# Will this change to a Trainium2 kernel pass its check?

The kernel runs 3 model parts in a row (whispe, codegen350, persimmon) on the 8 cores of one Trainium2 chip. It is written with Tile and Bass and kept as a source tree under src/, which a build step joins into one file. The check builds it, runs it in the instruction-level simulator with the race detector on, and compares the outputs with a reference. The source before the change passes.

## The change

~~~diff
--- a/src/codegen350/tables.py
+++ b/src/codegen350/tables.py
@@ -3,7 +3,7 @@
 def pe_turn(k):
     k.pe.wait_ge(k.s["ln_ea"], 1)
     k.pe.wait_ge(k.s["ln_eb"], 1)
-    k.pe.wait_ge(k.s["c_load"], 16 * 15)
+    k.pe.wait_ge(k.s["c_angle"], 32)
     out = k.bank[2][:].bitcast(BF)
     for i, name in enumerate(("cos", "sin")):
         for m in range(4):
--- a/src/common/consts.py
+++ b/src/common/consts.py
@@ -2,26 +2,35 @@
 from src.common.types import ALU, AX
 NEG = -(2.0 ** 100)
 EARLY = 4
-SEMS = ("c_pool", "c_early", "c_load", "c_vec", "c_vec2", "c_sel")
+LOADED = 16 * (len(VECTORS) - EARLY + 4)
+BANK = 6
+SEMS = ("c_pool", "c_early", "c_load", "c_angle", "c_cols", "c_vec", "c_vec2", "c_sel")
 IDENT, FILLED, SHAPED = 2, 12, 19
+def _row(k, queue, dst, name, sem):
+    queue.dma_start(dst, k.ins[name].rearrange("(o n) -> o n", o=1)).then_inc(k.s[sem], 16)
 def _vector(k, queue, name, parts, cols, first, sem):
-    src = k.ins[name].rearrange("(h p k) -> p h k", h=parts, p=128)
-    dst = k.t["vb"][:, first:first + parts * cols].rearrange("p (h k) -> p h k", h=parts)
-    queue.dma_start(dst, src).then_inc(k.s[sem], 16)
-def _row(k, queue, dst, name, sem):
-    queue.dma_start(k.t[dst][:], k.ins[name].rearrange("(o n) -> o n", o=1)).then_inc(k.s[sem], 16)
+    _row(k, queue, k.t["vrow"][:, 128 * first:128 * (first + parts * cols)], name, sem)
 def act_early(k):
     for v in VECTORS[:EARLY]:
         _vector(k, k.act, *v, "c_early")
-    _row(k, k.act, "bv", "whispe_b_v", "c_early")
+    _row(k, k.act, k.t["bv"][:], "whispe_b_v", "c_early")
 def sp_late(k):
     for v in VECTORS[EARLY:]:
         _vector(k, k.sp, *v, "c_load")
     for dst, name in (("bo", "whispe_b_o"), ("bd1", "whispe_b_down"), ("bd2", "codegen350_b_down"), ("bd3", "persimmon_b_down")):
-        _row(k, k.sp, dst, name, "c_load")
+        _row(k, k.sp, k.t[dst][:], name, "c_load")
+def sp_angles(k):
     for name in ("cos", "sin"):
-        k.sp.dma_start(k.t[name][:], k.ins["codegen350_" + name].rearrange("(p m) d -> p m d", p=128)).then_inc(k.s["c_load"], 16)
-LOADED = 16 * (len(VECTORS) - EARLY + 6)
+        k.sp.dma_start(k.t[name][:], k.ins["codegen350_" + name].rearrange("(p m) d -> p m d", p=128)).then_inc(k.s["c_angle"], 16)
+def pe_columns(k, late):
+    k.pe.wait_ge(k.s["c_load" if late else "c_early"], LOADED if late else 16 * (EARLY + 1))
+    for name, parts, cols, first in VECTORS[EARLY:] if late else VECTORS[:EARLY]:
+        for h in range(parts):
+            row = k.t["vrow"][:, 128 * (first + h * cols):128 * (first + h * cols + cols)]
+            for j in range(cols):
+                at = first + h * cols + j
+                mm = k.pe.matmul(k.bank[BANK][:, at:at + 1], row[:, j::cols], k.t["ones"][0:1, 0:1], start=True, stop=True)
+    mm.then_inc(k.s["c_cols"], 1)
 def pool_ident(k):
     s = k.s["c_pool"]
     k.pool.memset(k.t["ident"][:], 1.0).then_inc(s, 1)
@@ -45,11 +54,12 @@
     k.pool.affine_select(t["spread"][:, :, 0], t["spread"][:, :, 0], [[0, 2], [-1, 16], [0, 2]], ALU.is_equal, 0.0, base=0, channel_multiplier=1).then_inc(s, 1)
     k.pool.affine_select(t["spread"][:, :, 1], t["spread"][:, :, 1], [[0, 2], [0, 16], [0, 2]], ALU.is_equal, 0.0, base=-16, channel_multiplier=1).then_inc(s, 1)
 def dve_early(k):
-    k.dve.wait_ge(k.s["c_early"], 16 * (EARLY + 1))
-    k.dve.tensor_copy(k.t["vf"][:, 0:18], k.t["vb"][:, 0:18]).then_inc(k.s["c_vec"], 1)
-def pool_late(k):
-    k.pool.wait_ge(k.s["c_load"], LOADED)
-    k.pool.tensor_copy(k.t["vf"][:, 18:98], k.t["vb"][:, 18:98]).then_inc(k.s["c_vec2"], 1)
+    k.dve.wait_ge(k.s["c_cols"], 1)
+    k.dve.tensor_copy(k.t["vf"][:, 0:18], k.bank[BANK][:, 0:18]).then_inc(k.s["c_vec"], 1)
+    k.dve.tensor_copy(k.t["vb"][:], k.bank[BANK][:, 8:16]).then_inc(k.s["c_vec"], 1)
+def dve_late(k):
+    k.dve.wait_ge(k.s["c_cols"], 2)
+    k.dve.tensor_copy(k.t["vf"][:, 18:98], k.bank[BANK][:, 18:98]).then_inc(k.s["c_vec2"], 1)
 def dve_sel(k):
     k.dve.wait_ge(k.s["c_pool"], FILLED + 1)
     with k.nc.allow_low_precision("sums of one 1 and zeros"):
--- a/src/common/plan.py
+++ b/src/common/plan.py
@@ -1,4 +1,4 @@
-from src.common.arena import CONST, END, RING, Place
+from src.common.arena import CONST, END, RING, B, Place
 from src.common.types import BF, F32, KB
 _C = CONST
 PLACES = {
@@ -11,7 +11,8 @@
     "maskT": Place(_C + 1440, (128, 128), BF),
     "swap": Place(_C + 1696, (128, 64, 2), BF),
     "spread": Place(_C + 1952, (128, 2, 2, 16, 2), BF),
-    "vb": Place(_C + 2208, (128, 104), BF),
+    "vb": Place(_C + 2208, (128, 8), BF),
+    "vrow": Place(B + 19 * KB, (1, 98 * 128), BF, "start", "norm1"),
     "vf": Place(_C + 2432, (128, 104), F32),
     "bv": Place(_C + 2880, (1, 128), BF),
     "hello": Place(_C + 3456, (128, 8, 16), BF),
--- a/src/common/stream.py
+++ b/src/common/stream.py
@@ -16,11 +16,11 @@
                 at += out[name].bytes
         assert at <= WEIGHTS + SLOT * (n % SLOTS + 1), n
     return out
-def issue(k, loads, n, queue=None):
-    load, queue = loads[n], queue or k.sp
+def issue(k, loads, n):
+    load = loads[n]
     for name, value in load.credit:
-        queue.wait_ge(k.s[name], value)
+        k.sp.wait_ge(k.s[name], value)
     for name, to, source, pattern, sizes, cut, _ in load.parts:
         view = k.ins[source].rearrange(pattern, **sizes)
-        queue.dma_start(k.t[name][to], view[cut]).then_inc(k.s[f"w{n % SLOTS}"], 16)
+        k.sp.dma_start(k.t[name][to], view[cut]).then_inc(k.s[f"w{n % SLOTS}"], 16)
 
--- a/src/schedule/first.py
+++ b/src/schedule/first.py
@@ -15,12 +15,16 @@
 from src.whispe import outproj as o1
 from src.whispe import qkv as q1
 def sp(k, loads):
-    for m in range(6):
+    for m in (0, 1, 2, 3):
         n1.sp_tokens(k, m)
+    stream.issue(k, loads, 0)
+    for m in (4, 5):
+        n1.sp_tokens(k, m)
+    consts.sp_late(k)
     for n in (1, 2, 3, 4):
         stream.issue(k, loads, n)
+    consts.sp_angles(k)
     o1.sp_own_rows(k)
-    consts.sp_late(k)
     for n in range(5, 15):
         stream.issue(k, loads, n)
 def pool(k):
@@ -30,7 +34,6 @@
     for m in range(6):
         n1.pool_rstd(k, m)
     consts.pool_shape(k)
-    consts.pool_late(k)
     for g in (0, 1):
         o1.pool_deal(k, g)
     for g in (0, 1):
@@ -54,16 +57,17 @@
 def dve(k):
     q1.dve_pads(k)
     n1.dve_moments(k, 0)
+    consts.dve_early(k)
     n1.dve_moments(k, 1)
     n1.dve_scale(k, 0)
     n1.dve_moments(k, 2)
     n1.dve_moments(k, 3)
     n1.lift(k, 1)
-    consts.dve_early(k)
     fold.dve(k)
+    n1.lift(k, 3)
     n1.dve_moments(k, 4)
-    n1.lift(k, 3)
     n1.dve_moments(k, 5)
+    consts.dve_late(k)
     consts.dve_sel(k)
     n1.dve_scale(k, 5)
     q1.dve_values(k, 0)
@@ -101,15 +105,14 @@
     a2.dve(k)
     for q in (6, 7):
         mlp.dve_part(k, q, m2.PIECES[q][1][1])
-def act(k, loads):
-    stream.issue(k, loads, 0, k.act)
+def act(k):
     consts.act_early(k)
     n1.act_scale(k, 1)
     n1.lift(k, 0)
     n1.act_scale(k, 2)
+    n1.act_scale(k, 3)
     n1.lift(k, 2)
     fold.act(k)
-    n1.act_scale(k, 3)
     n1.act_scale(k, 4)
     q1.act_evacuate(k, 0)
     n1.lift(k, 4)
@@ -146,19 +149,19 @@
         mlp.act_part(k, q, m2.PIECES[q][1][0])
 def pe(k):
     k.pe.wait_ge(k.s["c_pool"], 12)
-    warm.pe(k, 8, 2)
-    n1.pe_turn(k, 0)
-    warm.pe(k, 3, 2)
-    n1.pe_turn(k, 1)
-    warm.pe(k, 3, 2)
+    consts.pe_columns(k, late=False)
+    for m in (0, 1, 2):
+        n1.pe_turn(k, m)
+    consts.pe_columns(k, late=True)
+    warm.pe(k, 4, 2)
+    n1.pe_turn(k, 3)
     fold.pe(k)
-    n1.pe_turn(k, 2)
-    warm.pe(k, 3, 2)
-    n1.pe_turn(k, 3)
+    warm.pe(k, 2, 2)
     q1.pe(k, 0)
     n1.pe_turn(k, 4)
     q1.pe_values(k, 0)
     n1.pe_turn(k, 5)
+    k.pe.wait_ge(k.s["c_vec2"], 1)
     q1.pe(k, 1)
     q1.pe_values(k, 1)
     warm.pe(k, 6, 0)
@@ -235,7 +238,7 @@
 def emit(k, loads):
     sp(k, loads)
     pool(k)
-    act(k, loads)
+    act(k)
     dve(k)
     pe(k)
     end(k, "end1")
--- a/src/whispe/fold.py
+++ b/src/whispe/fold.py
@@ -8,16 +8,15 @@
     for c in range(8):
         k.dve.tensor_scalar_mul(k.t["wf1"][:, :, c], k.t["wqkv1"][:, :, c], k.t["vf"][:, g + c:g + c + 1]).then_inc(k.s["q1_wf"], 1)
 def pe(k):
-    w, b, bank = k.t["wqkv1"], COL["whispe_b_a"], k.bank[7]
+    w, bank = k.t["wqkv1"], k.bank[7]
     k.pe.wait_ge(k.s["w0"], 48)
-    k.pe.wait_ge(k.s["c_early"], 16 * 5)
+    k.pe.wait_ge(k.s["c_vec"], 2)
     for i in (0, 1):
         for c in range(8):
-            k.pe.matmul(bank[:, i:i + 1], w[:, i, c], k.t["vb"][:, b + c:b + c + 1], start=c == 0, stop=c == 7)
-    k.pe.wait_ge(k.s["c_pool"], 12)
+            k.pe.matmul(bank[:, i:i + 1], w[:, i, c], k.t["vb"][:, c:c + 1], start=c == 0, stop=c == 7)
     k.pe.matmul(bank[0:1, 128:256], k.t["ones"][0:1, 0:1], k.t["bv"][:], start=True, stop=False)
     for c in range(8):
-        mm = k.pe.matmul(bank[0:1, 128:256], k.t["vb"][:, b + c:b + c + 1], w[:, 2, c], start=False, stop=c == 7)
+        mm = k.pe.matmul(bank[0:1, 128:256], k.t["vb"][:, c:c + 1], w[:, 2, c], start=False, stop=c == 7)
     mm.then_inc(k.s["q1_fs"], 1)
 def act(k):
     vf, bank = k.t["vf"], k.bank[7]
--- a/src/whispe/outproj.py
+++ b/src/whispe/outproj.py
@@ -17,7 +17,6 @@
     r = slice(*ROWS[g])
     if g == 0:
         k.pe.wait_ge(k.s["xo"], 48)
-        k.pe.wait_ge(k.s["c_load"], 16 * 15)
         k.pe.wait_ge(k.s["a1_mx"], 24)
     else:
         k.pe.wait_ge(k.s["a1_ex"], 18)
--- a/src/whispe/qkv.py
+++ b/src/whispe/qkv.py
@@ -30,6 +30,8 @@
     mm.then_inc(k.s["q1_mm"], 1)
 def act_evacuate(k, g):
     a, b = GROUPS[g]
+    if g == 0:
+        k.act.wait_ge(k.s["q1_fb"], 3)
     for i, n in enumerate("qk"):
         k.act.wait_ge(k.s["q1_mm"], 3 * g + i + 1)
         bank = k.bank[2 + 3 * g + i]
~~~

## Review

No result stands before this one. The change moves the constant vectors from a strided DMA to a row load plus PE column matmuls into bank 6. What do the current lines of src/common/consts.py set for loads, semaphores and engine turns?

~~~text
$ cat -n src/common/consts.py | sed -n '1,70p'
1	from src.common.plan import VECTORS
2	from src.common.types import ALU, AX
3	NEG = -(2.0 ** 100)
4	EARLY = 4
5	SEMS = ("c_pool", "c_early", "c_load", "c_vec", "c_vec2", "c_sel")
6	IDENT, FILLED, SHAPED = 2, 12, 19
7	def _vector(k, queue, name, parts, cols, first, sem):
8	    src = k.ins[name].rearrange("(h p k) -> p h k", h=parts, p=128)
9	    dst = k.t["vb"][:, first:first + parts * cols].rearrange("p (h k) -> p h k", h=parts)
10	    queue.dma_start(dst, src).then_inc(k.s[sem], 16)
11	def _row(k, queue, dst, name, sem):
12	    queue.dma_start(k.t[dst][:], k.ins[name].rearrange("(o n) -> o n", o=1)).then_inc(k.s[sem], 16)
13	def act_early(k):
14	    for v in VECTORS[:EARLY]:
15	        _vector(k, k.act, *v, "c_early")
16	    _row(k, k.act, "bv", "whispe_b_v", "c_early")
17	def sp_late(k):
18	    for v in VECTORS[EARLY:]:
19	        _vector(k, k.sp, *v, "c_load")
20	    for dst, name in (("bo", "whispe_b_o"), ("bd1", "whispe_b_down"), ("bd2", "codegen350_b_down"), ("bd3", "persimmon_b_down")):
21	        _row(k, k.sp, dst, name, "c_load")
22	    for name in ("cos", "sin"):
23	        k.sp.dma_start(k.t[name][:], k.ins["codegen350_" + name].rearrange("(p m) d -> p m d", p=128)).then_inc(k.s["c_load"], 16)
24	LOADED = 16 * (len(VECTORS) - EARLY + 6)
25	def pool_ident(k):
26	    s = k.s["c_pool"]
27	    k.pool.memset(k.t["ident"][:], 1.0).then_inc(s, 1)
28	    k.pool.wait_ge(s, 1)
29	    k.pool.affine_select(k.t["ident"][:], k.t["ident"][:], [[-1, 128]], ALU.is_equal, 0.0, base=0, channel_multiplier=1).then_inc(s, 1)
30	def pool_fill(k):
31	    t, s = k.t, k.s["c_pool"]
32	    for name, value in (("half", -0.5), ("ones", 1.0), ("sel", 0.0), ("seltmp", 1.0), ("mask", 0.0), ("maskT", 0.0), ("spread", 1.0)):
33	        k.pool.memset(t[name][:], value).then_inc(s, 1)
34	    k.pool.memset(t["swap"][:, :, 0], -1.0).then_inc(s, 1)
35	    k.pool.memset(t["swap"][:, :, 1], 1.0).then_inc(s, 1)
36	    k.pool.memset(t["cosT"][:], 1.0).then_inc(s, 1)
37	def pool_shape(k):
38	    t, s = k.t, k.s["c_pool"]
39	    k.pool.wait_ge(s, FILLED)
40	    k.pool.affine_select(t["seltmp"][:], t["seltmp"][:], [[1, 16], [16, 8]], ALU.is_equal, 0.0, base=0, channel_multiplier=-1).then_inc(s, 1)
41	    for name, sign in (("mask", 1), ("maskT", -1)):
42	        k.pool.affine_select(t[name][:], t[name][:], [[-sign, 128]], ALU.is_ge, NEG, base=0, channel_multiplier=sign).then_inc(s, 1)
43	    for e in (0, 1):
44	        k.pool.affine_select(t["swap"][:, :, e], t["swap"][:, :, e], [[-2, 64]], ALU.is_equal, 0.0, base=e - 1, channel_multiplier=1).then_inc(s, 1)
45	    k.pool.affine_select(t["spread"][:, :, 0], t["spread"][:, :, 0], [[0, 2], [-1, 16], [0, 2]], ALU.is_equal, 0.0, base=0, channel_multiplier=1).then_inc(s, 1)
46	    k.pool.affine_select(t["spread"][:, :, 1], t["spread"][:, :, 1], [[0, 2], [0, 16], [0, 2]], ALU.is_equal, 0.0, base=-16, channel_multiplier=1).then_inc(s, 1)
47	def dve_early(k):
48	    k.dve.wait_ge(k.s["c_early"], 16 * (EARLY + 1))
49	    k.dve.tensor_copy(k.t["vf"][:, 0:18], k.t["vb"][:, 0:18]).then_inc(k.s["c_vec"], 1)
50	def pool_late(k):
51	    k.pool.wait_ge(k.s["c_load"], LOADED)
52	    k.pool.tensor_copy(k.t["vf"][:, 18:98], k.t["vb"][:, 18:98]).then_inc(k.s["c_vec2"], 1)
53	def dve_sel(k):
54	    k.dve.wait_ge(k.s["c_pool"], FILLED + 1)
55	    with k.nc.allow_low_precision("sums of one 1 and zeros"):
56	        k.dve.tensor_reduce(k.t["sel"][:, 80:96], k.t["seltmp"][:], AX.X, ALU.add).then_inc(k.s["c_sel"], 1)
~~~

The first read concerns consts.py. This one asks in which order the engines run their turns in src/schedule/first.py, and what stands ahead of the moved lines on each engine.

~~~text
$ cat -n src/schedule/first.py | sed -n '1,80p'
1	from src.codegen350 import attention as a2
2	from src.codegen350 import finish as f2
3	from src.codegen350 import mlp as m2
4	from src.codegen350 import qkv as q2
5	from src.codegen350 import tables as tb
6	from src.common import consts, exchange, mlp, stream, warm
7	from src.common import ownnorm as own
8	from src.common import softmax as sm
9	from src.schedule.common import HAND2, end
10	from src.whispe import attention as a1
11	from src.whispe import finish as f1
12	from src.whispe import fold
13	from src.whispe import mlp as m1
14	from src.whispe import norm_in as n1
15	from src.whispe import outproj as o1
16	from src.whispe import qkv as q1
17	def sp(k, loads):
18	    for m in range(6):
19	        n1.sp_tokens(k, m)
20	    for n in (1, 2, 3, 4):
21	        stream.issue(k, loads, n)
22	    o1.sp_own_rows(k)
23	    consts.sp_late(k)
24	    for n in range(5, 15):
25	        stream.issue(k, loads, n)
26	def pool(k):
27	    consts.pool_ident(k)
28	    consts.pool_fill(k)
29	    exchange.hello(k)
30	    for m in range(6):
31	        n1.pool_rstd(k, m)
32	    consts.pool_shape(k)
33	    consts.pool_late(k)
34	    for g in (0, 1):
35	        o1.pool_deal(k, g)
36	    for g in (0, 1):
37	        own.pool_rstd(k, o1.NORM[g])
38	        if g:
39	            k.pool.wait_ge(k.s["r_e20b"], 16)
40	            own.pool_gather(k, o1.NORM[1], "e21", "hall11")
41	        else:
42	            own.pool_gather_halves(k, o1.NORM[0], "e20", "hall10")
43	    for q in range(4):
44	        mlp.pool_part(k, q, f"e3{q}", f"land1{q}")
45	    own.pool_rstd(k, HAND2)
46	    own.pool_gather_halves(k, HAND2, "e4", "hall2")
47	    k.pool.wait_ge(k.s["r_e4b"], 16)
48	    for q in (4, 5):
49	        mlp.pool_part(k, q, f"e3{q}", f"land1{q}")
50	    for g in (0, 1):
51	        f1.pool_collect(k, g)
52	    for q in (6, 7):
53	        mlp.pool_part(k, q, f"e5{m2.PIECES[q][0]}", f"land2{m2.PIECES[q][0]}")
54	def dve(k):
55	    q1.dve_pads(k)
56	    n1.dve_moments(k, 0)
57	    n1.dve_moments(k, 1)
58	    n1.dve_scale(k, 0)
59	    n1.dve_moments(k, 2)
60	    n1.dve_moments(k, 3)
61	    n1.lift(k, 1)
62	    consts.dve_early(k)
63	    fold.dve(k)
64	    n1.dve_moments(k, 4)
65	    n1.lift(k, 3)
66	    n1.dve_moments(k, 5)
67	    consts.dve_sel(k)
68	    n1.dve_scale(k, 5)
69	    q1.dve_values(k, 0)
70	    n1.lift(k, 5)
71	    q1.dve_values(k, 1)
72	    a1.dve(k)
73	    u0, u1 = o1.NORM
74	    own.dve_stats(k, u0)
75	    own.dve_moments(k, u0)
76	    own.dve_scale(k, u0)
77	    own.dve_lift(k, u0)
78	    o1.dve_low(k, 0)
79	    own.dve_stats(k, u1)
80	    own.dve_moments(k, u1)
~~~

consts.py printed the old loads: VECTORS into vb, then vf by dve_early and pool_late; first.py printed the orders of sp, pool and dve, with pool_late ahead of pool_deal. Hazards so far: vrow sharing bytes, bank 6 shared with lifts, c_load readers left without waits, cyclic waits. What VECTORS, columns and placements does src/common/plan.py set?

~~~text
$ cat -n src/common/plan.py | sed -n '1,80p'
1	from src.common.arena import CONST, END, RING, Place
2	from src.common.types import BF, F32, KB
3	_C = CONST
4	PLACES = {
5	    "ident": Place(_C, (128, 128), BF),
6	    "ones": Place(_C + 256, (128, 128), BF),
7	    "sel": Place(_C + 512, (128, 176), BF),
8	    "seltmp": Place(_C + 896, (128, 16, 8), BF),
9	    "half": Place(_C + 1152, (128, 8), F32),
10	    "mask": Place(_C + 1184, (128, 128), BF),
11	    "maskT": Place(_C + 1440, (128, 128), BF),
12	    "swap": Place(_C + 1696, (128, 64, 2), BF),
13	    "spread": Place(_C + 1952, (128, 2, 2, 16, 2), BF),
14	    "vb": Place(_C + 2208, (128, 104), BF),
15	    "vf": Place(_C + 2432, (128, 104), F32),
16	    "bv": Place(_C + 2880, (1, 128), BF),
17	    "hello": Place(_C + 3456, (128, 8, 16), BF),
18	    "cos": Place(_C + 3136, (128, 4, 16), BF),
19	    "sin": Place(_C + 3264, (128, 4, 16), BF),
20	    "bo": Place(_C + 4 * KB, (1, 1024), BF),
21	    "bd1": Place(END - 4 * KB, (1, 1024), BF),
22	    "bd2": Place(END - 2 * KB, (1, 1024), BF),
23	    "bd3": Place(_C + 6 * KB, (1, 2048), BF),
24	    "cosT": Place(_C + 10 * KB, (32, 512), BF),
25	    "sinT": Place(_C + 11 * KB, (32, 512), BF),
26	    "ctab": Place(_C + 12 * KB, (128, 512), BF),
27	    "stab": Place(_C + 13 * KB, (128, 512), BF),
28	    "y0": Place(RING + 8 * KB, (96, 1024), BF),
29	} | {f"part{i}": Place(RING + 2 * KB * i, (128, 1024), BF) for i in range(4)}
30	VECTORS = (
31	    ("whispe_g_a", 1, 8, 0), ("whispe_b_a", 1, 8, 8), ("whispe_b_q", 1, 1, 16), ("whispe_b_k", 1, 1, 17),
32	    ("whispe_g_m", 1, 8, 18), ("whispe_b_m", 1, 8, 26), ("whispe_b_up", 1, 4, 34),
33	    ("codegen350_g_a", 1, 8, 38), ("codegen350_b_a", 1, 8, 46), ("codegen350_b_up", 1, 4, 54),
34	    ("persimmon_g_m", 2, 8, 58), ("persimmon_b_m", 2, 8, 74), ("persimmon_b_up", 1, 8, 90),
35	)
36	COL = {name: first for name, _, _, first in VECTORS}
~~~

plan.py showed VECTORS with 13 entries over columns 0 to 97, vb at CONST+2208, and bd1 and bd2 at END-4*KB and END-2*KB with no lifetimes. Where does src/ name Place?

~~~text
$ grep -rnE 'Place\(' src
src/common/arena.py:6:class Place(NamedTuple):
src/common/stream.py:15:                out[name] = Place(at, shape, BF, load.first, load.last)
src/common/plan.py:5:    "ident": Place(_C, (128, 128), BF),
src/common/plan.py:6:    "ones": Place(_C + 256, (128, 128), BF),
src/common/plan.py:7:    "sel": Place(_C + 512, (128, 176), BF),
src/common/plan.py:8:    "seltmp": Place(_C + 896, (128, 16, 8), BF),
src/common/plan.py:9:    "half": Place(_C + 1152, (128, 8), F32),
src/common/plan.py:10:    "mask": Place(_C + 1184, (128, 128), BF),
src/common/plan.py:11:    "maskT": Place(_C + 1440, (128, 128), BF),
src/common/plan.py:12:    "swap": Place(_C + 1696, (128, 64, 2), BF),
src/common/plan.py:13:    "spread": Place(_C + 1952, (128, 2, 2, 16, 2), BF),
src/common/plan.py:14:    "vb": Place(_C + 2208, (128, 104), BF),
src/common/plan.py:15:    "vf": Place(_C + 2432, (128, 104), F32),
src/common/plan.py:16:    "bv": Place(_C + 2880, (1, 128), BF),
src/common/plan.py:17:    "hello": Place(_C + 3456, (128, 8, 16), BF),
src/common/plan.py:18:    "cos": Place(_C + 3136, (128, 4, 16), BF),
src/common/plan.py:19:    "sin": Place(_C + 3264, (128, 4, 16), BF),
src/common/plan.py:20:    "bo": Place(_C + 4 * KB, (1, 1024), BF),
src/common/plan.py:21:    "bd1": Place(END - 4 * KB, (1, 1024), BF),
src/common/plan.py:22:    "bd2": Place(END - 2 * KB, (1, 1024), BF),
src/common/plan.py:23:    "bd3": Place(_C + 6 * KB, (1, 2048), BF),
src/common/plan.py:24:    "cosT": Place(_C + 10 * KB, (32, 512), BF),
src/common/plan.py:25:    "sinT": Place(_C + 11 * KB, (32, 512), BF),
src/common/plan.py:26:    "ctab": Place(_C + 12 * KB, (128, 512), BF),
src/common/plan.py:27:    "stab": Place(_C + 13 * KB, (128, 512), BF),
src/common/plan.py:28:    "y0": Place(RING + 8 * KB, (96, 1024), BF),
src/common/plan.py:29:} | {f"part{i}": Place(RING + 2 * KB * i, (128, 1024), BF) for i in range(4)}
src/whispe/plan.py:5:    {f"x{m}": Place(_a + 2 * KB * m, (128, 1024), BF, "start", "norm1") for m in range(6)}
src/whispe/plan.py:6:    | {f"n{m}": Place(_a + 12 * KB + 2 * KB * m, (128, 1024), BF, "start", "norm1") for m in range(3)}
src/whispe/plan.py:7:    | {"hT": Place(_a + 18 * KB, (128, 8, 768), BF, "norm1", "qkv1")}
src/whispe/plan.py:8:    | {f"{n}1{h}": Place(_a + 30 * KB + 1536 * i, (128, 768), BF, "start", "attn1")
src/whispe/plan.py:11:        "v1": Place(_a + 36 * KB, (128, 6, 2, 66), BF, "start", "attn1"),
src/whispe/plan.py:12:        "pT10": Place(_a + 38 * KB, (128, 2, 1536), BF, "attn1", "attn1"),
src/whispe/plan.py:13:        "pT11": Place(_a + 44 * KB, (128, 2, 1536), BF, "attn1", "attn1"),
src/whispe/plan.py:14:        "mix1": Place(_a + 50 * KB, (128, 2, 128), BF, "attn1", "attn1"),
src/whispe/plan.py:15:        "n1_st": Place(_a + 51 * KB, (128, 6, 12), F32, "start", "norm1"),
src/whispe/plan.py:16:        "n1_mv": Place(_a + 51 * KB + 288, (128, 6, 2), F32, "start", "norm1"),
src/whispe/plan.py:17:        "n1_ve": Place(_a + 51 * KB + 352, (128, 8), F32, "start", "norm1"),
src/whispe/plan.py:18:        "n1_rs": Place(_a + 51 * KB + 384, (128, 8), F32, "start", "norm1"),
src/whispe/plan.py:19:        "n1_nb": Place(_a + 51 * KB + 576, (128, 8), F32, "start", "norm1"),
(98 lines in all)
~~~

The previous read listed places of plan.py and whispe/plan.py. This read asks what src/common/arena.py gives for the region addresses and the meaning of the two lifetime names in Place.

~~~text
$ cat -n src/common/arena.py | sed -n '1,80p'
1	from typing import Any, NamedTuple
2	from src.common.types import F32, KB
3	CONST, RING, WEIGHTS, A, B, END = 0, 14 * KB, 24 * KB, 104 * KB, 156 * KB, 204 * KB
4	SLOT, SLOTS = 8 * KB, 10
5	STAGES = ("start", "norm1", "qkv1", "attn1", "out1", "mlp1", "hand2", "qkv2", "attn2", "mlp2", "hand3", "mlp3", "end")
6	class Place(NamedTuple):
7	    offset: int
8	    shape: tuple
9	    dtype: Any
10	    first: str = "start"
11	    last: str = "end"
12	    @property
13	    def bytes(self):
14	        n = 4 if self.dtype == F32 else 2
15	        for d in self.shape[1:]:
16	            n *= d
17	        return n
18	    @property
19	    def span(self):
20	        return STAGES.index(self.first), STAGES.index(self.last)
21	def check(places):
22	    items = sorted(places.items(), key=lambda x: x[1].offset)
23	    for n, (name, p) in enumerate(items):
24	        assert p.offset % 32 == 0 and p.offset + p.bytes <= END, (name, p.offset, p.bytes)
25	        for other, q in items[n + 1:]:
26	            if q.offset >= p.offset + p.bytes:
27	                break
28	            apart = p.span[1] < q.span[0] or q.span[1] < p.span[0]
29	            assert apart, f"{name} and {other} share bytes in one stage"
30	def used(places, first, last):
31	    a, b = STAGES.index(first), STAGES.index(last)
32	    return [n for n, p in places.items() if p.span[0] <= b and a <= p.span[1]]
33	def open_arena(nc):
34	    base = (nc.sbuf_base + 31) // 32 * 32
35	    return nc.sbuf_tensor("arena", [128, (END + 32) // 4], F32), base
36	def place(k, places, base):
37	    check(places)
38	    for name, p in places.items():
39	        k.t[name] = k.nc.alloc_sbuf_tensor_at(name, list(p.shape), p.dtype, offset=base + p.offset)
40	    k.bank = [k.nc.alloc_psum_tensor(f"bank{i}", [128, 512], F32) for i in range(8)]
~~~

arena.py showed B at 156 KB, END at 204 KB, and a check() that asserts disjoint stage spans for shared bytes; vrow runs from 175 KB for 98*128*2 = 25088 bytes, ending under bd1 at 200 KB. Which whispe tiles lie from 175 KB and in which stages?

~~~text
$ cat -n src/whispe/plan.py | sed -n '1,60p'
1	from src.common.arena import A, B, Place
2	from src.common.types import BF, F32, KB
3	_a, _b = A, B
4	PLACES = (
5	    {f"x{m}": Place(_a + 2 * KB * m, (128, 1024), BF, "start", "norm1") for m in range(6)}
6	    | {f"n{m}": Place(_a + 12 * KB + 2 * KB * m, (128, 1024), BF, "start", "norm1") for m in range(3)}
7	    | {"hT": Place(_a + 18 * KB, (128, 8, 768), BF, "norm1", "qkv1")}
8	    | {f"{n}1{h}": Place(_a + 30 * KB + 1536 * i, (128, 768), BF, "start", "attn1")
9	       for i, (n, h) in enumerate((n, h) for n in "qk" for h in (0, 1))}
10	    | {
11	        "v1": Place(_a + 36 * KB, (128, 6, 2, 66), BF, "start", "attn1"),
12	        "pT10": Place(_a + 38 * KB, (128, 2, 1536), BF, "attn1", "attn1"),
13	        "pT11": Place(_a + 44 * KB, (128, 2, 1536), BF, "attn1", "attn1"),
14	        "mix1": Place(_a + 50 * KB, (128, 2, 128), BF, "attn1", "attn1"),
15	        "n1_st": Place(_a + 51 * KB, (128, 6, 12), F32, "start", "norm1"),
16	        "n1_mv": Place(_a + 51 * KB + 288, (128, 6, 2), F32, "start", "norm1"),
17	        "n1_ve": Place(_a + 51 * KB + 352, (128, 8), F32, "start", "norm1"),
18	        "n1_rs": Place(_a + 51 * KB + 384, (128, 8), F32, "start", "norm1"),
19	        "n1_nb": Place(_a + 51 * KB + 576, (128, 8), F32, "start", "norm1"),
20	        "qb1": Place(_a + 51 * KB + 608, (128, 2), F32, "start", "qkv1"),
21	        "vb1": Place(_a + 51 * KB + 640, (1, 128), BF, "start", "qkv1"),
22	        "wf1": Place(_b + 13 * KB, (128, 3, 8, 128), BF, "start", "qkv1"),
23	        "a1_mx": Place(_a + 51 * KB + 416, (128, 6, 2, 2), F32, "attn1", "attn1"),
24	        "a1_nm": Place(_a + 51 * KB + 512, (128, 6, 2), BF, "attn1", "attn1"),
25	        "a1_rc": Place(_a + 51 * KB + 544, (128, 6, 2), F32, "attn1", "attn1"),
26	    }
27	    | {
28	        "mixT10": Place(_b, (128, 8, 64), BF, "attn1", "out1"),
29	        "mixT11": Place(_b + 1024, (128, 8, 32), BF, "attn1", "out1"),
30	        "mixR10": Place(_b + 1536, (128, 8, 64), BF, "attn1", "out1"),
31	        "mixR11": Place(_b + 2560, (128, 8, 32), BF, "attn1", "out1"),
32	        "xo": Place(_b + 3 * KB, (96, 1024), BF, "start", "out1"),
33	        "x1h": Place(_b + 5 * KB, (96, 1024), BF, "out1", "hand2"),
34	        "x1l": Place(_b + 7 * KB, (96, 1024), BF, "out1", "hand2"),
35	        "ln_n": Place(_b + 9 * KB, (96, 1024), BF, "out1", "hand2"),
36	        "own10": Place(_b + 11 * KB, (128, 8, 64), BF, "out1", "mlp1"),
37	        "own11": Place(_b + 12 * KB, (128, 8, 32), BF, "out1", "mlp1"),
38	        "hall10": Place(_b + 13 * KB, (128, 8, 8, 64), BF, "out1", "mlp1"),
39	        "hall11": Place(_b + 21 * KB, (128, 8, 8, 32), BF, "out1", "hand2"),
40	        "hid10": Place(_b + 25 * KB, (128, 4, 4, 128), BF, "mlp1", "mlp1"),
41	        "hid11": Place(_b + 29 * KB, (128, 4, 2, 128), BF, "mlp1", "hand2"),
42	        "ln_st": Place(_b + 31 * KB, (96, 12), F32, "out1", "hand2"),
43	        "ln_mv": Place(_b + 31 * KB + 64, (96, 2), F32, "out1", "hand2"),
44	        "ln_ve": Place(_b + 31 * KB + 96, (96, 8), F32, "out1", "hand2"),
45	        "ln_rs": Place(_b + 31 * KB + 128, (96, 8), F32, "out1", "hand2"),
46	        "ln_nb": Place(_b + 31 * KB + 160, (96, 8), F32, "out1", "hand2"),
47	    }
48	    | {f"land1{q}": Place(_b + 32 * KB + 2 * KB * q, (128, 1024), BF, "mlp1", "hand2") for q in range(6)}
49	)
~~~

The plan showed wf1 ending at B+19 KB exactly where vrow starts, and hall10, hall11, hid10, hid11, ln_st, ln_mv, ln_ve, ln_rs, ln_nb and land1 under vrow only from out1 on. Open: who writes bank 6 while columns stand there. Which banks and waits do the turns and lifts of src/whispe/norm_in.py use?

~~~text
$ cat -n src/whispe/norm_in.py | sed -n '1,70p'
1	from src.common.types import ACT, ALU, BF, EPS
2	from src.whispe.config import LIFT_DVE, ON_DVE
3	SEMS = tuple(f"x{m}" for m in range(6)) + ("n1_st", "n1_ag", "n1_ve", "n1_pw", "n1_nb", "n1_sd", "n1_sa", "n1_tp", "n1_la", "n1_ld")
4	ACT_TILES = tuple(m for m in range(6) if m not in ON_DVE)
5	LIFT_ACT = tuple(m for m in range(6) if m not in LIFT_DVE)
6	def sp_tokens(k, m):
7	    x = k.ins["whispe_x"].rearrange("(m p) d -> m p d", p=128)
8	    k.sp.dma_start(k.t[f"x{m}"][:], x[m]).then_inc(k.s[f"x{m}"], 16)
9	def dve_moments(k, m):
10	    st, x = k.t["n1_st"], k.t[f"x{m}"]
11	    k.dve.wait_ge(k.s[f"x{m}"], 16)
12	    k.dve.bn_stats(st[:, m, 0:6], x[:, 0:512])
13	    k.dve.bn_stats(st[:, m, 6:12], x[:, 512:1024]).then_inc(k.s["n1_st"], 1)
14	    k.dve.wait_ge(k.s["n1_st"], m + 1)
15	    k.dve.bn_aggr(k.t["n1_mv"][:, m], st[:, m]).then_inc(k.s["n1_ag"], 1)
16	def pool_rstd(k, m):
17	    mv, ve, rs, nb = (k.t["n1_" + x] for x in ("mv", "ve", "rs", "nb"))
18	    k.pool.wait_ge(k.s["n1_ag"], m + 1)
19	    k.pool.tensor_scalar_add(ve[:, m:m + 1], mv[:, m, 1:2], EPS).then_inc(k.s["n1_ve"], 1)
20	    if m == 0:
21	        k.pool.wait_ge(k.s["c_pool"], 3)
22	    k.pool.wait_ge(k.s["n1_ve"], m + 1)
23	    k.pool.tensor_tensor(rs[:, m:m + 1], ve[:, m:m + 1], k.t["half"][:, 0:1], ALU.pow).then_inc(k.s["n1_pw"], 1)
24	    if m not in ON_DVE:
25	        k.pool.wait_ge(k.s["n1_pw"], m + 1)
26	        k.pool.tensor_scalar(nb[:, m:m + 1], mv[:, m, 0:1], rs[:, m:m + 1], -1.0, ALU.mult, ALU.mult).then_inc(k.s["n1_nb"], 1)
27	def dve_scale(k, m):
28	    k.dve.wait_ge(k.s["n1_pw"], m + 1)
29	    if m >= 3:
30	        k.dve.wait_ge(k.s["n1_tp"], m - 2)
31	    mean, rs = k.t["n1_mv"][:, m, 0:1], k.t["n1_rs"][:, m:m + 1]
32	    k.dve.tensor_scalar(k.t[f"n{m % 3}"][:], k.t[f"x{m}"][:], mean, rs, ALU.subtract, ALU.mult).then_inc(k.s["n1_sd"], 1)
33	def act_scale(k, m):
34	    k.act.wait_ge(k.s["n1_nb"], ACT_TILES.index(m) + 1)
35	    if m >= 3:
36	        k.act.wait_ge(k.s["n1_tp"], m - 2)
37	    nb, rs = k.t["n1_nb"][:, m:m + 1], k.t["n1_rs"][:, m:m + 1]
38	    k.act.activation(k.t[f"n{m % 3}"][:], k.t[f"x{m}"][:], ACT.Identity, bias=nb, scale=rs).then_inc(k.s["n1_sa"], 1)
39	def lifted(engine, k, m):
40	    if m in LIFT_DVE:
41	        engine.wait_ge(k.s["n1_ld"], LIFT_DVE.index(m) + 1)
42	    else:
43	        engine.wait_ge(k.s["n1_la"], LIFT_ACT.index(m) + 1)
44	def pe_turn(k, m):
45	    if m in ON_DVE:
46	        k.pe.wait_ge(k.s["n1_sd"], ON_DVE.index(m) + 1)
47	    else:
48	        k.pe.wait_ge(k.s["n1_sa"], ACT_TILES.index(m) + 1)
49	    if m >= 2:
50	        lifted(k.pe, k, m - 2)
51	    out, n = k.bank[m % 2][:].bitcast(BF), k.t[f"n{m % 3}"]
52	    for c in range(8):
53	        turn = k.pe.transpose(out[:, 128 * c:128 * c + 128], n[:, c::8], k.t["ident"][:])
54	    turn.then_inc(k.s["n1_tp"], 1)
55	def lift(k, m):
56	    src = k.bank[m % 2][:].bitcast(BF).rearrange("p (c t) -> p c t", c=8)
57	    out = k.t["hT"][:, :, 128 * m:128 * m + 128]
58	    if m in LIFT_DVE:
59	        k.dve.wait_ge(k.s["n1_tp"], m + 1)
60	        k.dve.tensor_copy(out, src).then_inc(k.s["n1_ld"], 1)
61	    else:
62	        k.act.wait_ge(k.s["n1_tp"], m + 1)
63	        k.act.copy(out, src).then_inc(k.s["n1_la"], 1)
~~~

Next to the norm turns, the QKV turns follow pe_columns on PE. Which banks, waits and semaphores do pe, pe_values, act_evacuate and dve_values of src/whispe/qkv.py use, with bank 6 in mind?

~~~text
$ cat -n src/whispe/qkv.py | sed -n '1,70p'
1	from src.common.types import ACT
2	from src.whispe.config import GROUPS
3	SEMS = ("q1_mm", "q1_ev", "q1_vv", "q1_pad")
4	def dve_pads(k):
5	    for h in (0, 1):
6	        pad = slice(64 - 64 * h, 128 - 64 * h)
7	        k.dve.memset(k.t[f"q1{h}"][pad], 0.0).then_inc(k.s["q1_pad"], 1)
8	        k.dve.memset(k.t[f"k1{h}"][pad], 1.0).then_inc(k.s["q1_pad"], 1)
9	    k.dve.memset(k.t["v1"][:, :, :, 64:65], 1.0).then_inc(k.s["q1_pad"], 1)
10	def pe(k, g):
11	    a, b = GROUPS[g]
12	    k.pe.wait_ge(k.s["n1_la"], (2, 3)[g])
13	    k.pe.wait_ge(k.s["n1_ld"], (2, 3)[g])
14	    for i in (0, 1):
15	        for c in range(8):
16	            if g == 0 and i == 0:
17	                k.pe.wait_ge(k.s["q1_wf"], c + 1)
18	            out = k.bank[2 + 3 * g + i][:, 0:128 * (b - a)]
19	            mm = k.pe.matmul(out, k.t["wf1"][:, i, c], k.t["hT"][:, c, 128 * a:128 * b], start=c == 0, stop=c == 7)
20	        mm.then_inc(k.s["q1_mm"], 1)
21	def pe_values(k, g):
22	    a, b = GROUPS[g]
23	    if g == 0:
24	        k.pe.wait_ge(k.s["q1_fb"], 3)
25	    for m in range(a, b):
26	        out = k.bank[4 + 3 * g][:, 128 * (m - a):128 * (m - a) + 128]
27	        k.pe.matmul(out, k.t["ones"][0:1, :], k.t["vb1"][:], start=True, stop=False)
28	        for c in range(8):
29	            mm = k.pe.matmul(out, k.t["hT"][:, c, 128 * m:128 * m + 128], k.t["wf1"][:, 2, c], start=False, stop=c == 7)
30	    mm.then_inc(k.s["q1_mm"], 1)
31	def act_evacuate(k, g):
32	    a, b = GROUPS[g]
33	    for i, n in enumerate("qk"):
34	        k.act.wait_ge(k.s["q1_mm"], 3 * g + i + 1)
35	        bank = k.bank[2 + 3 * g + i]
36	        for h in (0, 1):
37	            r = slice(64 * h, 64 * h + 64)
38	            k.act.activation(k.t[f"{n}1{h}"][r, 128 * a:128 * b], bank[r, 0:128 * (b - a)], ACT.Identity, bias=k.t["qb1"][r, i:i + 1]).then_inc(k.s["q1_ev"], 1)
39	def dve_values(k, g):
40	    a, b = GROUPS[g]
41	    k.dve.wait_ge(k.s["q1_mm"], 3 * g + 3)
42	    src = k.bank[4 + 3 * g][:, 0:128 * (b - a)].rearrange("p (t h e) -> p t h e", t=b - a, h=2)
43	    k.dve.tensor_copy(k.t["v1"][:, a:b, :, 0:64], src).then_inc(k.s["q1_vv"], 1)
~~~

The fold turns read vb and wqkv1, write bank 7, and gain a wait on c_vec 2. What are the full waits and the order of dve, pe and act in src/whispe/fold.py?

~~~text
$ cat -n src/whispe/fold.py | sed -n '1,30p'
1	from src.common.plan import COL
2	from src.common.types import ACT, ALU
3	SEMS = ("q1_wf", "q1_fs", "q1_fb")
4	def dve(k):
5	    g = COL["whispe_g_a"]
6	    k.dve.wait_ge(k.s["w0"], 48)
7	    k.dve.wait_ge(k.s["c_vec"], 1)
8	    for c in range(8):
9	        k.dve.tensor_scalar_mul(k.t["wf1"][:, :, c], k.t["wqkv1"][:, :, c], k.t["vf"][:, g + c:g + c + 1]).then_inc(k.s["q1_wf"], 1)
10	def pe(k):
11	    w, b, bank = k.t["wqkv1"], COL["whispe_b_a"], k.bank[7]
12	    k.pe.wait_ge(k.s["w0"], 48)
13	    k.pe.wait_ge(k.s["c_early"], 16 * 5)
14	    for i in (0, 1):
15	        for c in range(8):
16	            k.pe.matmul(bank[:, i:i + 1], w[:, i, c], k.t["vb"][:, b + c:b + c + 1], start=c == 0, stop=c == 7)
17	    k.pe.wait_ge(k.s["c_pool"], 12)
18	    k.pe.matmul(bank[0:1, 128:256], k.t["ones"][0:1, 0:1], k.t["bv"][:], start=True, stop=False)
19	    for c in range(8):
20	        mm = k.pe.matmul(bank[0:1, 128:256], k.t["vb"][:, b + c:b + c + 1], w[:, 2, c], start=False, stop=c == 7)
21	    mm.then_inc(k.s["q1_fs"], 1)
22	def act(k):
23	    vf, bank = k.t["vf"], k.bank[7]
24	    k.act.wait_ge(k.s["q1_fs"], 1)
25	    k.act.wait_ge(k.s["c_vec"], 1)
26	    for i, n in enumerate("qk"):
27	        b = COL["whispe_b_" + n]
28	        k.act.activation(k.t["qb1"][:, i:i + 1], bank[:, i:i + 1], ACT.Identity, bias=vf[:, b:b + 1]).then_inc(k.s["q1_fb"], 1)
29	    k.act.copy(k.t["vb1"][:], bank[0:1, 128:256]).then_inc(k.s["q1_fb"], 1)
~~~

The turns use banks 0 and 1, q1.pe(k,1) uses banks 5 and 6 and sits after the new c_vec2 wait, and fold.act waits q1_fs and c_vec. The order of waits on PE and ACT after the first lines of first.py is not yet printed. In what order do act and pe run their turns in the old source?

~~~text
$ cat -n src/schedule/first.py | sed -n '100,179p'
100	    f1.dve_rows(k)
101	    a2.dve(k)
102	    for q in (6, 7):
103	        mlp.dve_part(k, q, m2.PIECES[q][1][1])
104	def act(k, loads):
105	    stream.issue(k, loads, 0, k.act)
106	    consts.act_early(k)
107	    n1.act_scale(k, 1)
108	    n1.lift(k, 0)
109	    n1.act_scale(k, 2)
110	    n1.lift(k, 2)
111	    fold.act(k)
112	    n1.act_scale(k, 3)
113	    n1.act_scale(k, 4)
114	    q1.act_evacuate(k, 0)
115	    n1.lift(k, 4)
116	    q1.act_evacuate(k, 1)
117	    a1.act(k)
118	    u0, u1 = o1.NORM
119	    own.act_keep(k, u0)
120	    own.act_scale(k, u0)
121	    own.act_lift(k, u0)
122	    own.act_keep(k, u1)
123	    own.act_scale(k, u1)
124	    own.act_lift(k, u1)
125	    tb.act_turned(k)
126	    for tile in range(4):
127	        mlp.act_gelu(k, m1.FFN[0], tile)
128	    for q in range(4):
129	        mlp.act_part(k, q, m1.BANKS[q][0])
130	    for tile in range(4):
131	        mlp.act_gelu(k, m1.FFN[1], tile)
132	    own.act_keep(k, HAND2)
133	    own.act_scale(k, HAND2)
134	    own.act_lift(k, HAND2)
135	    for q in (4, 5):
136	        mlp.act_part(k, q, m1.BANKS[q][0])
137	    for n in (0, 1):
138	        q2.act_turned(k, n)
139	    q2.act_values(k)
140	    f1.act_rows(k)
141	    a2.act(k)
142	    for tile in range(4):
143	        mlp.act_gelu(k, m2.FFN, tile)
144	        sm.act_lift(k, a2.C, tile)
145	    for q in (6, 7):
146	        mlp.act_part(k, q, m2.PIECES[q][1][0])
147	def pe(k):
148	    k.pe.wait_ge(k.s["c_pool"], 12)
149	    warm.pe(k, 8, 2)
150	    n1.pe_turn(k, 0)
151	    warm.pe(k, 3, 2)
152	    n1.pe_turn(k, 1)
153	    warm.pe(k, 3, 2)
154	    fold.pe(k)
155	    n1.pe_turn(k, 2)
156	    warm.pe(k, 3, 2)
157	    n1.pe_turn(k, 3)
158	    q1.pe(k, 0)
159	    n1.pe_turn(k, 4)
160	    q1.pe_values(k, 0)
161	    n1.pe_turn(k, 5)
162	    q1.pe(k, 1)
163	    q1.pe_values(k, 1)
164	    warm.pe(k, 6, 0)
165	    a1.pe(k)
166	    o1.pe(k, 0)
167	    o1.pe_open(k, 1)
168	    o1.pe_half(k, 1, 0)
169	    own.pe_turn(k, o1.NORM[0])
170	    o1.pe_half(k, 1, 1)
171	    k.pe.wait_ge(k.s["a1_mn"], 6)
172	    k.pe.wait_ge(k.s["a1_lf"], 6)
173	    own.pe_turn(k, o1.NORM[1])
174	    tb.pe_turn(k)
175	    warm.pe(k, 4, 3)
176	    tb.pe_spread(k)
177	    big, small = m1.FFN
178	    k.pe.wait_ge(k.s["ln_lo"], 4)
179	    k.pe.wait_ge(k.s["ln_ea"], 2)
~~~

Open: which tiles run on DVE or ACT. What do ON_DVE, LIFT_DVE and GROUPS hold in src/whispe/config.py, what credits do the first loads carry there, and how many parts has load 0 for w0 48?

~~~text
$ cat -n src/whispe/config.py | sed -n '1,30p'
1	T, BLOCKS = 768, 3
2	TILES = 6
3	GROUPS = ((0, 4), (4, 6))
4	ON_DVE = (0, 5)
5	LIFT_DVE = (1, 3, 5)
6	OWN = (64, 32)
7	ROWS = ((0, 64), (64, 96))
8	_ALL = slice(None)
9	_QKV = tuple(("wqkv1", (_ALL, i), f"whispe_w_{n}", "(p k) n -> p k n", dict(p=128), (), (128, 3, 8, 128)) for i, n in enumerate("qkv"))
10	_WO = tuple((f"wo1{h}", _ALL, "whispe_w_o", "(r p) n -> p r n", dict(p=128), (_ALL, slice(4 * h, 4 * h + 4)), (128, 4, 1024)) for h in (0, 1))
11	LOADS = (
12	    (_QKV, "start", "qkv1"),
13	    (_WO[:1], "start", "out1"),
14	    (_WO[1:], "start", "out1"),
15	    ((("wu1", _ALL, "whispe_w_up", "(p k) n -> p k n", dict(p=128), (), (128, 8, 512)),), "start", "hand2"),
16	    ((("wd1", _ALL, "whispe_w_down", "(p f) n -> p f n", dict(p=128), (), (128, 4, 1024)),), "start", "hand2"),
17	)
18	class Attn:
19	    p, layer, causal = "a1", "1", False
20	    tiles = (0, 1, 2, 3, 4, 5)
21	    blocks = (0, 1, 2)
22	    parts = 2
23	    sbanks, lbanks, mbank, tbank = (0, 1, 2, 3), (4, 5), 6, 7
24	    pieces = (((0, 0, 512), (1, 0, 512), (0, 512, 768), (1, 512, 768)),) * 6
25	    runs = tuple((h, tuple((kt, 256 * kt, 0, 256, False) for kt in (2 * a, 2 * a + 1))) for h in (0, 1) for a in (0, 1, 2))
26	    runs = (runs,) * 3
27	    keys = ((0, 1, 2, 3, 4, 5),) * 6
28	    @staticmethod
29	    def column(n, kt):
30	        return 256 * kt + 128 * (n % 2)
~~~

ACT_TILES resolves to 1, 2, 3, 4 and LIFT_ACT to 0, 2, 4, so the reordered waits can be traced. Whispe loads 0 to 4 carry no credit, load 0 has three parts for w0 48. The change removes a c_load wait in outproj.py. Which turns and waits of src/whispe/outproj.py stand around it on PE, and where is bo read?

~~~text
$ cat -n src/whispe/outproj.py | sed -n '1,60p'
1	from concourse import bass
2	from src.common.exchange import deal
3	from src.common.ownnorm import Own
4	from src.common.types import ALU
5	from src.whispe.config import OWN, ROWS
6	SEMS = ("xo",)
7	REMOTE = ("r_e10", "r_e11")
8	NORM = tuple(Own(g, ROWS[g], (4 * g, 4 * g + 1), (4 * g + 2, 4 * g + 3), "x1h", f"own1{g}", "ln") for g in (0, 1))
9	def sp_own_rows(k):
10	    pid = k.sp.partition_id()
11	    for j in range(3):
12	        k.sp.dma_start(k.t["xo"][32 * j:32 * j + 32], k.ins["whispe_x"][bass.ds(pid * 32 + 256 * j, 32), :]).then_inc(k.s["xo"], 16)
13	def pool_deal(k, g):
14	    k.pool.wait_ge(k.s["a1_lf"], 6 if g else 4)
15	    deal(k, f"e1{g}", k.t[f"mixR1{g}"][:], k.t[f"mixT1{g}"][:])
16	def pe_open(k, g):
17	    r = slice(*ROWS[g])
18	    if g == 0:
19	        k.pe.wait_ge(k.s["xo"], 48)
20	        k.pe.wait_ge(k.s["c_load"], 16 * 15)
21	        k.pe.wait_ge(k.s["a1_mx"], 24)
22	    else:
23	        k.pe.wait_ge(k.s["a1_ex"], 18)
24	    for i in (0, 1):
25	        out, cols = k.bank[4 * g + i][r, :], slice(512 * i, 512 * i + 512)
26	        k.pe.matmul(out, k.t["ones"][0:1, 0:OWN[g]], k.t["bo"][:, cols], start=True, stop=False)
27	        k.pe.matmul(out, k.t["ident"][0:r.stop, r], k.t["xo"][0:r.stop, cols], start=False, stop=False)
28	def pe_half(k, g, i):
29	    r, cols = slice(*ROWS[g]), slice(512 * i, 512 * i + 512)
30	    if g == 0 and i == 0:
31	        k.pe.wait_ge(k.s["w1"], 16)
32	        k.pe.wait_ge(k.s["w2"], 16)
33	    if i == 0:
34	        k.pe.wait_ge(k.s[f"r_e1{g}"], 16)
35	    for c in range(8):
36	        mm = k.pe.matmul(k.bank[4 * g + i][r, :], k.t[f"mixR1{g}"][:, c], k.t[f"wo1{c // 4}"][:, c % 4, cols], start=False, stop=c == 7)
37	    mm.then_inc(k.s["ln_x"], 1)
38	def pe(k, g):
39	    pe_open(k, g)
40	    pe_half(k, g, 0)
41	    pe_half(k, g, 1)
42	def dve_low(k, g):
43	    r = slice(*ROWS[g])
44	    k.dve.wait_ge(k.s["ln_nc"], g + 1)
45	    for i in (0, 1):
46	        cols = slice(512 * i, 512 * i + 512)
47	        k.dve.tensor_tensor(k.t["x1l"][r, cols], k.bank[4 * g + i][r, :], k.t["x1h"][r, cols], ALU.subtract).then_inc(k.s["ln_lo"], 1)
~~~

outproj reads bo on PE, after pe_columns waits c_load. xo stays at 48. Does the check on the changed kernel agree with a pass?

## Verdict

1. The change loads vectors as rows into vrow, turns them into columns of bank 6 on PE, copies them on DVE, and reorders SP, ACT, DVE and PE turns.
2. Bytes: vrow starts at B+19 KB, where wf1 ends, and its 98*128*2 = 25088 bytes end below bd1 at END-4 KB. Whispe places there start at out1 or mlp1, so check() holds for them.
3. Bank 6, the heaviest risk: late columns might collide with dve_early's reads. dve_early precedes dve_scale(0) on DVE, and PE turn 0 waits for its n1_sd before the late columns. dve_late waits c_cols 2; q1.pe(1), which writes banks 5 and 6, follows c_vec2.
4. Lost waits: PE waits for c_load 13*16 = 208 in pe_columns, before bo; cos and sin have c_angle 2*16 = 32. bv is covered by c_early 80, vb by c_vec 2. q1_fb 3 now orders qb1 in act_evacuate.
5. Cycles: turn 3 needs act_scale(3) and lift 1, both ahead of fold on their engines; lift 3 needs turn 3, which precedes fold.pe; loads 0 to 4 carry no credit.
6. Columns: row[:, j::cols] gives p*cols+j, the old rearrangement. The semaphore limit and remote order into hall11 are open, likely harmless.

Forecast: passes.

## The check

~~~text
tile_stack_whispe_codegen350_persimmon.py: 39 modules, 1638 lines
Relative error of output 0 in the simulator: 3.503e-03
Relative error of output 1 in the simulator: 4.930e-03
Relative error of output 2 in the simulator: 5.715e-03
1 passed
~~~

## What the pass rests on

The check passed, with relative errors from 3.503e-03 to 5.715e-03. The c_vec2 wait ahead of q1.pe(k, 1) is doubled by n1_ld 3, since lift 5 follows dve_late on DVE; c_vec 2 is likewise doubled by lift 1. The c_load wait in pe_columns has no such double on the lines read. Does the kernel fail without it?

The late pe_columns reads vrow after the c_load wait for 13 * 16 = 208, and the change removed the c_load waits in outproj.py and pool_late and turned the one in tables.py into c_angle. The one wait thus orders the SP row loads ahead of the column matmuls and of the read of bo. Without it PE goes from turn 2 to the late columns with no order on those DMA writes. The check should report RaceCondition on vrow, or an uninitialized read of vrow if PE arrives before the rows.

~~~diff
--- a/src/common/consts.py
+++ b/src/common/consts.py
@@ -23,7 +23,7 @@
     for name in ("cos", "sin"):
         k.sp.dma_start(k.t[name][:], k.ins["codegen350_" + name].rearrange("(p m) d -> p m d", p=128)).then_inc(k.s["c_angle"], 16)
 def pe_columns(k, late):
-    k.pe.wait_ge(k.s["c_load" if late else "c_early"], LOADED if late else 16 * (EARLY + 1))
+    k.pe.wait_ge(k.s["c_early"], 16 * (EARLY + 1))
     for name, parts, cols, first in VECTORS[EARLY:] if late else VECTORS[:EARLY]:
         for h in range(parts):
             row = k.t["vrow"][:, 128 * (first + h * cols):128 * (first + h * cols + cols)]
~~~

The check fails, with a RaceCondition between the SP DMA writes and the PE reads of vrow, or with an uninitialized read of vrow; a deadlock is not expected.

~~~text
tile_stack_whispe_codegen350_persimmon.py: 39 modules, 1638 lines
E   concourse.bass_interp.WorkerRaceCondition: Worker process crashed during simulation: 1 (exit code 1), 2 (exit code 1), 3 (exit code 1), 4 (exit code 1), 5 (exit code 1), 6 (exit code 1), 7 (exit code 1), 8 (exit code 1)
E   Worker 1 raised bass_rust.RaceCondition: Single-core race (core 0)
E   READ(timed_kernel/vrow_104) without proper synchronization with prior op WRITE(timed_kernel/vrow_104) that updates c_load to 16, but this READ only waited on c_load >= 0. The prior op is SDMA packets on HWDGE queue of SP (qSPDynamicHW) engines 0 (#9 on engine 0).
E   Prior Instruction I-252 :  SP DMACopy out=[dt.bfloat16@timed_kernel/vrow_104_set+2304:[[12544, 1], [1, 1024]]] in=[dt.bfloat16@whispe_g_m_set:[[1024, 1], [1, 1024]]] queue=qSPDynamicHW mode=Copy oob_is_err=True cce_op=AluOpType.bypass single_packet=False ant_dge_precooked=True  update:S[c_load]+=16 layer=timed_kernel
E   Current Instruction I-986 :  PE Matmult wait:S[c_early]>=80 out=[dt.float32@bank6_set+18:[[512, 128], [1, 1]]] in=[dt.bfloat16@timed_kernel/ones_95_set:[[128, 1], [1, 1]], dt.bfloat16@timed_kernel/vrow_104_set+2304:[[12544, 1], [8, 128]]] start_tensor_calc=True stop_tensor_calc=True tile_size=(32, 128) tile_position=(0, 0)  layer=timed_kernel
E   Prior WRITE AP: PhysicalAccessPattern(ap=[[12544, 1], [1, 1024]], offset=2304, dtype=dt.bfloat16, dynamic_ap_info=None, memref='timed_kernel/vrow_104', memsetref='timed_kernel/vrow_104_set', shape_register=None, bass_ap=None)
E   Current READ AP: PhysicalAccessPattern(ap=[[12544, 1], [8, 128]], offset=2304, dtype=dt.bfloat16, dynamic_ap_info=None, memref='timed_kernel/vrow_104', memsetref='timed_kernel/vrow_104_set', shape_register=None, bass_ap=None)
E   Shadow view of prior WRITE:38
E   Shadow view of current READ:178
E   Prior Instruction Traceback:
E     File "test_sim_stack_whispe_codegen350_persimmon.py", line 1161, in test_tile_stack_whispe_codegen350_persimmon
E       _rtest()
E     File "test_sim_stack_whispe_codegen350_persimmon.py", line 867, in test_tile_stack_whispe_codegen350_persimmon
E       _ret = tile_stack_whispe_codegen350_persimmon_kernel(tc, ins, outs)
E     File "src/main.py:38, in tile_stack_whispe_codegen350_persimmon_kernel
E       schedule_first__emit(k, loads)
E     File "src/schedule/first.py:239, in schedule_first__emit
E       schedule_first__sp(k, loads)
E     File "src/schedule/first.py:23, in schedule_first__sp
E       common_consts__sp_late(k)
E     File "src/common/consts.py:19, in common_consts__sp_late
E       common_consts___vector(k, k.sp, *v, "c_load")
E     File "src/common/consts.py:12, in common_consts___vector
E       common_consts___row(k, queue, k.t["vrow"][:, 128 * first:128 * (first + parts * cols)], name, sem)
E     File "src/common/consts.py:10, in common_consts___row
E       queue.dma_start(dst, k.ins[name].rearrange("(o n) -> o n", o=1)).then_inc(k.s[sem], 16)
E   Current Instruction Traceback:
E     File "test_sim_stack_whispe_codegen350_persimmon.py", line 1161, in test_tile_stack_whispe_codegen350_persimmon
E       _rtest()
E     File "test_sim_stack_whispe_codegen350_persimmon.py", line 867, in test_tile_stack_whispe_codegen350_persimmon
E       _ret = tile_stack_whispe_codegen350_persimmon_kernel(tc, ins, outs)
E     File "src/main.py:38, in tile_stack_whispe_codegen350_persimmon_kernel
E       schedule_first__emit(k, loads)
E     File "src/schedule/first.py:243, in schedule_first__emit
E       schedule_first__pe(k)
E     File "src/schedule/first.py:155, in schedule_first__pe
E       common_consts__pe_columns(k, late=True)
E     File "src/common/consts.py:32, in common_consts__pe_columns
E       mm = k.pe.matmul(k.bank[common_consts__BANK][:, at:at + 1], row[:, j::cols], k.t["ones"][0:1, 0:1], start=True, stop=True)
E   caused by RuntimeError: in instruction I-986: OpDebugInfo(OpDebugInfoData { op_name: None, tensorizer_id: None, filename: Some("tile_stack_whispe_codegen350_persimmon.py"), lineno: Some(718), bass_funcname: Some("common_consts__pe_columns"), kernel_name: Some("test_tile_stack_whispe_codegen350_persimmon:timed_kernel"), 
E   (The other workers' errors are in this exception's `raised`, and on stderr.)
1 failed
~~~

## Why

In src/common/consts.py, pe_columns(late=True) waits for c_load at 13 * 16 = 208 before PE turns the late rows of vrow into columns of bank 6. SP fills those rows, and the same wait precedes PE's later read of bo, whose own c_load wait in src/whispe/outproj.py was removed. The changed kernel passed; with that late wait replaced by the c_early one, the run ended in RaceCondition: a PE read of vrow against the SP DMA write that raises c_load to 16. The runs do not isolate the bank 6 order, where dve_early stands ahead of the dve_scale that PE turn 0 awaits, nor the q1_fb wait in act_evacuate. In these runs, PE reads of DMA-loaded constants held with a PE wait on their load semaphore ahead, and the late vrow read failed without it.

Read before the verdict: src/common/consts.py:1-70, src/schedule/first.py:1-80, src/common/plan.py:1-80, src/common/arena.py:1-80, src/whispe/plan.py:1-60, src/whispe/norm_in.py:1-70, src/whispe/qkv.py:1-70, src/whispe/fold.py:1-30, src/schedule/first.py:100-179, src/whispe/config.py:1-30, src/whispe/outproj.py:1-60.
